# Will this change to a Trainium2 kernel pass its check?

The kernel runs 4 model parts in a row (deberta, vae, musicgen, opt350) on the 8 cores of one Trainium2 chip. It is written with Tile and Bass and kept as a source tree under src/, which a build step joins into one file. The check builds it, runs it in the instruction-level simulator with the race detector on, and compares the outputs with a reference. The source before the change passes.

## The change

~~~diff
--- a/src/common/exchange.py
+++ b/src/common/exchange.py
@@ -5,6 +5,11 @@
 from src.common.kit import CORES
 GROUP = [list(range(CORES))]
 NODE = 128
+def _route(core, xor):
+    to = get_cc_xor_peer_info(core, xor)
+    return dict(pid=to.peer_pid, routing_id=to.peer_routing_id, dma_engine_mask=to.peer_dma_mask)
+def _engines(core, xor):
+    return _route(core ^ xor, xor)["dma_engine_mask"].bit_count()
 @dataclass
 class Land:
     buf: str
@@ -39,6 +44,23 @@
         guard.__exit__(None, None, None)
         self.open()
         return tiles
+    def spread(self, name, src, senders):
+        now, tiles, (dst,), guard, cc = self.now
+        assert now == name, (now, name)
+        (sem,) = cc.sems
+        for arm in self.kit.tc.SwitchCoreId([mybir.EngineType.Pool], n=NODE):
+            rank = arm.logical % CORES
+            if rank in senders:
+                for to in set(range(CORES)) - {rank}:
+                    cc.remote_dma(dst[:, rank, :], src, remote_sem=sem, **_route(arm.logical, rank ^ to))
+                self.kit.nc.gpsimd.tensor_copy(dst[:, rank, :], src)
+            else:
+                cc.wait_entry_barrier(synchronizes=[])
+            others = [s for s in senders if s != rank]
+            cc.wait_inc(sem, sum(_engines(arm.logical, rank ^ s) for s in others), acquire=[dst])
+        guard.__exit__(None, None, None)
+        self.open()
+        return tiles
     def to_root(self, name, land, sends, gate):
         assert self.todo.pop(0) == (name, ())
         with self.kit.tc.collective(replica_groups=GROUP, shared_outs=land, sems=1, stream=name) as cc:
@@ -46,15 +68,12 @@
             for arm in self.kit.tc.SwitchCoreId([mybir.EngineType.Pool], n=NODE):
                 rank = arm.logical % CORES
                 if rank:
-                    to = get_cc_xor_peer_info(arm.logical, rank)
-                    route = dict(pid=to.peer_pid, routing_id=to.peer_routing_id, dma_engine_mask=to.peer_dma_mask)
                     for dst, src in sends(rank):
-                        order.after(self.kit, cc.remote_dma(dst, src, remote_sem=sem, **route), gate, "send to rank 0 late")
+                        dma = cc.remote_dma(dst, src, remote_sem=sem, **_route(arm.logical, rank))
+                        order.after(self.kit, dma, gate, "send to rank 0 late")
                 else:
                     cc.wait_entry_barrier(synchronizes=[])
-                    peers = range(1, CORES)
-                    engines = [get_cc_xor_peer_info(arm.logical ^ r, r).peer_dma_mask.bit_count() for r in peers]
-                    cc.wait_inc(sem, sum(e * len(sends(r)) for e, r in zip(engines, peers)), acquire=land)
+                    cc.wait_inc(sem, sum(_engines(arm.logical, r) * len(sends(r)) for r in range(1, CORES)), acquire=land)
         self.open()
 def at_root(kit, stores, gate):
     for arm in kit.tc.SwitchCoreId([mybir.EngineType.SP], n=NODE):
--- a/src/musicgen/layer.py
+++ b/src/musicgen/layer.py
@@ -1,7 +1,7 @@
 from src.common import warm
 from src.musicgen import attention, ffn
 def hand_over(kit, meanwhile):
-    (kit.state["m_odd"],) = kit.post.gather("m_odd", (kit.state["v_y1"][1::2, :], "R p c -> S p R c"))
+    (kit.state["m_odd"],) = kit.post.spread("m_odd", kit.state["v_y1"][0:64, :], (0, 1))
     meanwhile()
     warm.up(kit, "m.warm", 12)
 def run(kit, fills):
--- a/src/musicgen/plan.py
+++ b/src/musicgen/plan.py
@@ -22,7 +22,7 @@
         Buf("m_memT", (MT, 128), BF16, "v_c1", "m_self"),
         Buf("m_shift", (128,), BF16, "d_load", "m_self"),
         Buf("m_mask", (128,), BF16, "d_load", "m_self"),
-        Buf("m_odd", (8, 512), BF16, "v_qkv", "m_self"),
+        Buf("m_odd", (2, 512), BF16, "v_qkv", "m_self"),
         Buf("m_x", (D,), F32, "m_self", "m_ffn", copies=2),
         Buf("m_n", (D,), BF16, "m_self", "m_ffn"),
         Buf("m_hT", (KT, 128), BF16, "m_self", "m_ffn"),
--- a/src/vae/attention.py
+++ b/src/vae/attention.py
@@ -4,6 +4,7 @@
 from src.vae import conv
 from src.vae.config import C, KT, POS, SCALE
 from src.vae.plan import VECS
+ODD_FIRST = ((slice(0, 64), 1), (slice(64, 128), 0))
 def block(t, k, f):
     return t[:, k, 128 * f : 128 * f + 128]
 def turn_keys_weight(kit):
@@ -45,7 +46,8 @@
     warm.up(kit, "v.warm", 7, 2)
     ps = kit.bank("v.x2n", [128, C])
     for t in range(KT):
-        nc.tensor.transpose(ps[:, 128 * t : 128 * t + 128], x2[:, t, :], kit.ident32[:])
+        for rows, first in ODD_FIRST:
+            nc.tensor.transpose(ps[rows, 128 * t : 128 * t + 128], x2[:, t, first::2], kit.ident32[:])
     x2n = kit.state["v_x2n"] = kit.sb("v_x2n")
     nc.scalar.copy(x2n[:], ps[:])
     warm.up(kit, "v.warm", 7, 2)
@@ -82,8 +84,11 @@
         moved(kit, o, f, mixT, st["v_a"][:, f : f + 1], st["v_b"][:, f : f + 1])
     square(kit, st["v_wv"], mixT, valT, lambda f: 1.0, lambda f: VECS.column(kit, "b_v", f), "v.val")
     ps = kit.bank("v.wo", [128, C])
-    pairs = [(valT[:, f, :], st["v_wo"][:, f, :]) for f in range(KT)]
-    accumulate(nc, ps[:], [(kit.ones[0:1, :], st["v_bo"][0:1, :])] + pairs)
+    for i in range(KT + 1):
+        for rows, first in ODD_FIRST:
+            lhsT = valT[:, i - 1, first::2] if i else kit.ones[0:1, 0:64]
+            rhs = st["v_wo"][:, i - 1, :] if i else st["v_bo"][0:1, :]
+            nc.tensor.matmul(ps[rows, :], lhsT, rhs, start=i == 0, stop=i == KT)
     y1 = st["v_y1"] = kit.sb("v_y1")
     nc.vector.tensor_add(y1[:], ps[:], st["v_x2n"][:])
 
--- a/src/vae/layer.py
+++ b/src/vae/layer.py
@@ -9,6 +9,10 @@
     kit.state["v_land"] = land
     kit.post.to_root("y1", [land[:]], lambda r: [(land[:, r, :], y1[:])], gate)
 def store(kit, gate):
-    out, y1, land = kit.outs[1], kit.state["v_y1"], kit.state["v_land"]
-    exchange.at_root(kit, [(out[0:128, :], y1[:]), (out[128:1024, :].rearrange("(r p) c -> p r c", p=128), land[:, 1:8, :])], gate)
+    y1, land = kit.state["v_y1"], kit.state["v_land"]
+    out = kit.outs[1][:, :].rearrange("(r q two) c -> two q r c", two=2, q=64)
+    stores = []
+    for rows, first in attention.ODD_FIRST:
+        stores += [(out[first, :, 0, :], y1[rows, :]), (out[first, :, 1:8, :], land[rows, 1:8, :])]
+    exchange.at_root(kit, stores, gate)
 
~~~

## Review

The diff replaces a gather of the odd rows of v_y1 by a spread from cores 0 and 1 and regroups the rows of v_y1 by parity. This read of src/common/exchange.py asks how the existing gather and send paths wait and order their transfers.

~~~text
$ cat -n src/common/exchange.py | sed -n '1,75p'
1	from dataclasses import dataclass
2	from concourse import mybir
3	from concourse.replica_groups import get_cc_xor_peer_info
4	from src.common import order
5	from src.common.kit import CORES
6	GROUP = [list(range(CORES))]
7	NODE = 128
8	@dataclass
9	class Land:
10	    buf: str
11	    copy: int = 0
12	    shape: tuple = None
13	    rows: int = 128
14	class Post:
15	    def __init__(self, kit, meetings):
16	        self.kit, self.todo, self.now = kit, list(meetings), None
17	        self.open()
18	    def open(self):
19	        if not self.todo or not self.todo[0][1]:
20	            return
21	        name, lands = self.todo.pop(0)
22	        tiles = [self.kit.sb(l.buf, copy=l.copy, shape=l.shape) for l in lands]
23	        aps = [t[0 : l.rows] for t, l in zip(tiles, lands)]
24	        guard = self.kit.tc.collective(replica_groups=GROUP, shared_outs=aps, sems=len(aps))
25	        self.now = name, tiles, aps, guard, guard.__enter__()
26	    def gather(self, name, *parts):
27	        return self._send(name, "repeat", parts)
28	    def scatter(self, name, *parts):
29	        return self._send(name, "rearrange", parts)
30	    def _send(self, name, how, parts):
31	        now, tiles, aps, guard, cc = self.now
32	        assert now == name, (now, name)
33	        incs = [
34	            cc.remote_dma_broadcast_einops(dst, src, remote_sem=sem, **{how: pattern})
35	            for sem, dst, (src, pattern) in zip(cc.sems, aps, parts)
36	        ]
37	        for sem, inc, dst in zip(cc.sems, incs, aps):
38	            cc.wait_inc(sem, inc, acquire=[dst])
39	        guard.__exit__(None, None, None)
40	        self.open()
41	        return tiles
42	    def to_root(self, name, land, sends, gate):
43	        assert self.todo.pop(0) == (name, ())
44	        with self.kit.tc.collective(replica_groups=GROUP, shared_outs=land, sems=1, stream=name) as cc:
45	            (sem,) = cc.sems
46	            for arm in self.kit.tc.SwitchCoreId([mybir.EngineType.Pool], n=NODE):
47	                rank = arm.logical % CORES
48	                if rank:
49	                    to = get_cc_xor_peer_info(arm.logical, rank)
50	                    route = dict(pid=to.peer_pid, routing_id=to.peer_routing_id, dma_engine_mask=to.peer_dma_mask)
51	                    for dst, src in sends(rank):
52	                        order.after(self.kit, cc.remote_dma(dst, src, remote_sem=sem, **route), gate, "send to rank 0 late")
53	                else:
54	                    cc.wait_entry_barrier(synchronizes=[])
55	                    peers = range(1, CORES)
56	                    engines = [get_cc_xor_peer_info(arm.logical ^ r, r).peer_dma_mask.bit_count() for r in peers]
57	                    cc.wait_inc(sem, sum(e * len(sends(r)) for e, r in zip(engines, peers)), acquire=land)
58	        self.open()
59	def at_root(kit, stores, gate):
60	    for arm in kit.tc.SwitchCoreId([mybir.EngineType.SP], n=NODE):
61	        if arm.logical % CORES == 0:
62	            for out, src in stores:
63	                order.after(kit, kit.nc.sync.dma_start(out=out, in_=src), gate, "store late")
~~~

The old path uses one broadcast plus wait_inc on the count the call returns; to_root uses per-core arms on Pool with an explicit call of wait_entry_barrier in the receiver arm. The reader of m_odd should stand in src/musicgen/attention.py, which src/musicgen/layer.py imports. Which rows and ranks of m_odd does that reader use, and through which instructions?

~~~text
$ cat -n src/musicgen/attention.py | sed -n '1,75p'
1	from src.common import norms, warm
2	from src.common.kit import ACT, ALU, AX, BF16
3	from src.common.matmul import accumulate
4	from src.musicgen.config import EPS, KT
5	from src.musicgen.plan import VECS
6	def rows_in(kit):
7	    nc, odd = kit.nc, kit.state["m_odd"]
8	    ps = kit.bank("m.x", [128, 512])
9	    nc.tensor.matmul(ps[:], kit.ident[0:64, :], odd[0:64, 0, :], start=True, stop=False)
10	    kit.mark("m_in", nc.tensor.matmul(ps[:], kit.state["m_shift"][0:64, :], odd[0:64, 1, :], start=False, stop=True))
11	    return ps
12	def norm_T(kit, i, x, width, gain, bias):
13	    nc = kit.nc
14	    n, hT = kit.sb("m_n"), kit.sb("m_hT")
15	    norms.rows(kit, x[:, :width], n[:, :width], kit.sb("m_st", copy=i), EPS, kit.state["m_mhalf"][:])
16	    tiles = width // 128
17	    ps = [kit.bank("m.nT", [128, tiles // 2, 128], BF16, i) for i in range(2)]
18	    for k in range(tiles):
19	        nc.tensor.transpose(ps[k % 2][:, k // 2, :], n[:, 128 * k : 128 * k + 128], kit.ident[:])
20	    for k in range(KT):
21	        g, b, src = VECS.column(kit, gain, k), VECS.column(kit, bias, k), ps[k % 2][:, k % tiles // 2, :]
22	        if k % 2:
23	            nc.scalar.activation(hT[:, k, :], src, ACT.Identity, bias=b, scale=g)
24	        else:
25	            nc.vector.tensor_scalar(hT[:, k, :], src, g, b, ALU.mult, ALU.add)
26	    return hT
27	def heads(kit, w, hT, i, out, scale=None):
28	    ps = kit.bank("m.qkv", [128, 128], i=i)
29	    accumulate(kit.nc, ps[:], ((w[:, k, :], hT[:, k, :]) for k in range(KT)))
30	    if scale is None:
31	        kit.nc.scalar.copy(out[:], ps[:])
32	    else:
33	        kit.nc.vector.tensor_scalar_mul(out[:], ps[:], scale)
34	def attend(kit, i, qT, kT, v, mask, meanwhile):
35	    nc = kit.nc
36	    s = kit.bank("m.s", [128, 2, 512])
37	    scores = s[:, :, 0:128]
38	    for h in range(2):
39	        r = slice(64 * h, 64 * h + 64)
40	        nc.tensor.matmul(scores[:, h, :], qT[r, :], kT[r, :], start=True, stop=mask is None)
41	    if mask is not None:
42	        for h in range(2):
43	            nc.tensor.matmul(scores[:, h, :], kit.ident[:], mask[:], start=False, stop=True)
44	    warm.up(kit, "m.warm", 5, 2)
45	    st, prob = kit.sb("m_st", copy=2 + i), kit.sb("m_P")
46	    nc.vector.tensor_reduce(st[:, 0:2], scores, AX.X, ALU.max, negate=True)
47	    for h in range(2):
48	        nc.scalar.activation(prob[:, h, :], scores[:, h, :], ACT.Exp, bias=st[:, h : h + 1], accum_out=st[:, 2 + h : 3 + h])
49	    nc.vector.reciprocal(st[:, 4:6], st[:, 2:4])
50	    for h in range(2):
51	        nc.vector.tensor_scalar_mul(prob[:, h, :], prob[:, h, :], st[:, 4 + h : 5 + h])
52	    ps = kit.bank("m.pT", [128, 2, 128], BF16)
53	    for h in range(2):
54	        nc.tensor.transpose(ps[:, h, :], prob[:, h, :], kit.ident[:])
55	    PT = kit.sb("m_PT")
56	    nc.vector.tensor_copy(PT[:], ps[:])
57	    o = kit.bank("m.o", [128, 128])
58	    for h in range(2):
59	        nc.tensor.matmul(o[64 * h : 64 * h + 64, :], v[:, 64 * h : 64 * h + 64], PT[:, h, :], start=True, stop=True)
60	    mixT = kit.sb("m_mixT", copy=i)
61	    nc.vector.tensor_copy(mixT[:], o[:])
62	    (mixes,) = kit.post.gather(f"m_mix{i}", (mixT[:], "R p c -> S p R c"))
63	    meanwhile()
64	    warm.up(kit, "m.warm", 8, 1)
65	    return mixes
66	def project(kit, i, mixes, w, x, twice):
67	    nc = kit.nc
68	    out = kit.sb("m_x", copy=1 - i)
69	    for half in range(2):
70	        ps = kit.bank("m.wo", [128, 512], i=half)
71	        cols = slice(512 * half, 512 * half + 512)
72	        mms = accumulate(nc, ps[:], ((mixes[:, k, :], w[:, k, cols]) for k in range(KT)))
73	        if half == 0:
74	            kit.mark(f"m_mix{i}", mms[0])
75	        nc.vector.tensor_add(out[:, cols], ps[:], x[:, 0:512] if twice else x[:, cols])
~~~

odd[0:64, 0, :] and odd[0:64, 1, :] are the two ranks read, by PE matmuls at src/musicgen/attention.py lines 9 and 10, so ranks 0 and 1 suffice in content. Hazards: (a) entry barrier and semaphore of a collective with six silent cores, (b) half-bank transposes and matmuls, (c) lost synchronisation of cores. Where does the library define the collective calls?

~~~text
$ grep -rnE 'def (collective|remote_dma|remote_dma_broadcast_einops|wait_entry_barrier|wait_inc|SwitchCoreId|_?entry_barrier.*|get_cc_xor_peer_info)\b' lib/concourse
(library or docs, not printed)
~~~

Line 1108 of lib/concourse/tile.py holds remote_dma. Does it emit the entry-barrier wait itself, and on what does it depend?

~~~text
$ cat -n lib/concourse/tile.py | sed -n '1108,1187p'
(library or docs, not printed)
~~~

Line 2266 holds tc.collective. How many semaphores and barrier signals does it set up, and when is a semaphore used again?

~~~text
$ cat -n lib/concourse/tile.py | sed -n '2266,2345p'
(library or docs, not printed)
~~~

remote_dma at line 1136 carries the entry-barrier wait once, and the ready signal goes out when the collective opens. In the old gather each core's later ready signal followed data from every peer; with two senders this may be lost. How does Tile keep signals of successive barriers apart?

~~~text
$ cat -n lib/concourse/tile.py | sed -n '2345,2424p'
(library or docs, not printed)
~~~

The lines that follow hold the body of the allocator. Which barrier semaphore and which wait value does each collective take?

~~~text
$ cat -n lib/concourse/tile.py | sed -n '2425,2504p'
(library or docs, not printed)
~~~

alternate_barrier_sems and _meets_in_order look like the library's tools for signals that overtake. Where are they explained and computed?

~~~text
$ grep -rnE 'alternate_barrier_sems|_meets_in_order|_waited_on_every_path|overtak' lib/concourse/tile.py
(library or docs, not printed)
~~~

lib/concourse/tile.py lines 2363 to 2367 ask for alternating barrier semaphores where a body does not tie every core to every other; in spread only ranks 0 and 1 send, and m_odd is opened without it, so a later signal may count for an open barrier wait. Does the simulator detect such a semaphore race, and where?

~~~text
$ grep -rnE '[Ss]emaphore race|race.detect|SemaphoreRace|sem_race|different increments|could (also )?be met' lib/concourse
(library or docs, not printed)
~~~

Lines 1857 to 1920 of lib/concourse/tile.py compute the keys. Does m_odd, opened at src/common/exchange.py line 24 without a stream, share its barrier set with m_mix0?

~~~text
$ cat -n lib/concourse/tile.py | sed -n '1852,1931p'
(library or docs, not printed)
~~~

For a collective with neither alternate_barrier_sems nor an entry, the barrier key holds the groups and the stream, so m_odd and m_mix0 use one set, and lib/concourse/race_detector.pyi line 42 names a SemaphoreRace. Does the library state when an increment ahead of a peer's wait is raised?

~~~text
$ grep -rnE 'alternate_barrier_sems|sim_assert_convergent|SemaphoreRace|next barrier|counts? for the (wrong|previous)' lib/concourse
(library or docs, not printed)
~~~

The library grep gave lib/concourse/tile.py line 2571, a message on signalling the next barrier early. Does this check at closing refuse spread, whose arms each wait once, or does it cover skipped waits alone?

~~~text
$ cat -n lib/concourse/tile.py | sed -n '2528,2585p'
(library or docs, not printed)
~~~

Line 2567 of lib/concourse/tile.py refuses just a skipped entry wait, and all arms of spread wait, so the build likely accepts it. The barrier shared by m_odd and m_mix0 stays unprotected. Does the check report that race?

## Verdict

1. The change replaces the m_odd gather by sends from ranks 0 and 1; cores 2 to 7 wait for the entry barrier and the arrivals from ranks 0 and 1.
2. m_odd and m_mix0 open without a stream (exchange.py line 24), so they share one barrier set (tile.py lines 1861 to 1863). The m_mix0 ready signal waits for the core's own m_odd arrivals (tile.py 2425, 2489).
3. Before, arrivals came from all peers, each sent behind that peer's m_odd entry wait; no m_mix0 signal could reach a core still at that wait.
4. Now core 2 needs arrivals from ranks 0 and 1, nothing from core 3. Its m_mix0 signal can reach core 3 before core 3's m_odd entry wait is met and stand in for another core's missing first signal. Lines 2363 to 2367 demand alternate_barrier_sems for such bodies; spread does not pass it. The closing assertion (2567) concerns skipped waits, and no arm skips.
5. Content: rows_in reads ranks 0 and 1; y1[0:64] holds odd rows; store maps both halves back; to_root sends whole tiles. Values hold on these lines.
6. Half-bank matmuls resemble m.o; PE placement rules were not read: open, likely harmless.
7. The heaviest risk is step 4; the detector has SemaphoreRace, its rule was not read, and it likely reports it.

Forecast: semaphore race.

## The check

~~~text
tile_stack_deberta_vae_musicgen_opt350.py: 41 modules, 1756 lines
E   concourse.bass_interp.WorkerRaceCondition: Worker process crashed during simulation: 3 (exit code 1), 4 (exit code 1), 5 (exit code 1), 6 (exit code 1), 7 (exit code 1), 8 (exit code 1)
E   Worker 3 raised bass_rust.SemaphoreRace: core 3 (I-3324) increments semaphore 255:monotonic_255 from 82 to 84 and is ordered neither after Pool (I-6676)'s wait for it >= 80 nor after core 5 (I-2840) (incremented it to 66), core 3 (I-2840) (incremented it to 68), core 4 (I-2840) (incremented it to 70), core 7 (I-2840) (incremented it to 72), core 2 (I-2840) (incremented it to 74), core 1 (I-2840) (incremented it to 76), core 6 (I-2840) (incremented it to 78), core 0 (I-2840) (incremented it to 80), which that wait counted: on hardware it may land first and be what that wait saw instead.
E   (The other workers' errors are in this exception's `raised`, and on stderr.)
1 failed
~~~

## Finding the cause

The check reports a SemaphoreRace on monotonic_255 between core 3's I-3324 and the wait for at least 80. Which other errors did the remaining workers raise, and do any of them name a tile or another semaphore?

~~~text
$ grep -rnE 'raised|SemaphoreRace|RaceCondition|I-2840|I-3324|I-6676' check.log
31:bass_rust.SemaphoreRace: core 3 (I-3324) increments semaphore 255:monotonic_255 from 80 to 82 and is ordered neither after Pool (I-6650)'s wait for it >= 80 nor after core 5 (I-2840) (incremented it to 66), core 3 (I-2840) (incremented it to 68), core 4 (I-2840) (incremented it to 70), core 7 (I-2840) (incremented i
47:bass_rust.SemaphoreRace: core 3 (I-3324) increments semaphore 255:monotonic_255 from 80 to 82 and is ordered neither after Pool (I-6656)'s wait for it >= 80 nor after core 5 (I-2840) (incremented it to 66), core 3 (I-2840) (incremented it to 68), core 4 (I-2840) (incremented it to 70), core 7 (I-2840) (incremented i
63:bass_rust.SemaphoreRace: core 3 (I-3324) increments semaphore 255:monotonic_255 from 82 to 84 and is ordered neither after Pool (I-6676)'s wait for it >= 80 nor after core 5 (I-2840) (incremented it to 66), core 3 (I-2840) (incremented it to 68), core 4 (I-2840) (incremented it to 70), core 7 (I-2840) (incremented i
79:bass_rust.SemaphoreRace: core 5 (I-3324) increments semaphore 255:monotonic_255 from 82 to 84 and is ordered neither after Pool (I-6681)'s wait for it >= 80 nor after core 3 (I-2840) (incremented it to 66), core 5 (I-2840) (incremented it to 68), core 4 (I-2840) (incremented it to 70), core 7 (I-2840) (incremented i
95:bass_rust.SemaphoreRace: core 3 (I-3324) increments semaphore 255:monotonic_255 from 82 to 84 and is ordered neither after Pool (I-6668)'s wait for it >= 80 nor after core 5 (I-2840) (incremented it to 66), core 3 (I-2840) (incremented it to 68), core 4 (I-2840) (incremented it to 70), core 7 (I-2840) (incremented i
111:bass_rust.SemaphoreRace: core 3 (I-3324) increments semaphore 255:monotonic_255 from 82 to 84 and is ordered neither after Pool (I-6662)'s wait for it >= 80 nor after core 4 (I-2840) (incremented it to 66), core 5 (I-2840) (incremented it to 68), core 3 (I-2840) (incremented it to 70), core 7 (I-2840) (incremented 
125:E   concourse.bass_interp.WorkerRaceCondition: Worker process crashed during simulation: 3 (exit code 1), 4 (exit code 1), 5 (exit code 1), 6 (exit code 1), 7 (exit code 1), 8 (exit code 1)
126:E   Worker 3 raised bass_rust.SemaphoreRace: core 3 (I-3324) increments semaphore 255:monotonic_255 from 82 to 84 and is ordered neither after Pool (I-6676)'s wait for it >= 80 nor after core 5 (I-2840) (incremented it to 66), core 3 (I-2840) (incremented it to 68), core 4 (I-2840) (incremented it to 70), core 7 (I
127:E   (The other workers' errors are in this exception's `raised`, and on stderr.)
~~~

A barrier set of its own for m_odd costs further monotonic semaphores. Which rules or limits does lib/concourse/bass.py set when it allocates them?

~~~text
$ grep -rnE '_get_or_alloc_barrier_monotonic_sems|monotonic.*(limit|exhaust|run out|at most)|assert.*monotonic' lib/concourse/bass.py
(library or docs, not printed)
~~~

The patch acts where m_odd opens. What do lines 14 to 63 of the changed src/common/exchange.py hold?

~~~text
$ cat -n src/common/exchange.py | sed -n '1,64p'
1	from dataclasses import dataclass
2	from concourse import mybir
3	from concourse.replica_groups import get_cc_xor_peer_info
4	from src.common import order
5	from src.common.kit import CORES
6	GROUP = [list(range(CORES))]
7	NODE = 128
8	def _route(core, xor):
9	    to = get_cc_xor_peer_info(core, xor)
10	    return dict(pid=to.peer_pid, routing_id=to.peer_routing_id, dma_engine_mask=to.peer_dma_mask)
11	def _engines(core, xor):
12	    return _route(core ^ xor, xor)["dma_engine_mask"].bit_count()
13	@dataclass
14	class Land:
15	    buf: str
16	    copy: int = 0
17	    shape: tuple = None
18	    rows: int = 128
19	class Post:
20	    def __init__(self, kit, meetings):
21	        self.kit, self.todo, self.now = kit, list(meetings), None
22	        self.open()
23	    def open(self):
24	        if not self.todo or not self.todo[0][1]:
25	            return
26	        name, lands = self.todo.pop(0)
27	        tiles = [self.kit.sb(l.buf, copy=l.copy, shape=l.shape) for l in lands]
28	        aps = [t[0 : l.rows] for t, l in zip(tiles, lands)]
29	        guard = self.kit.tc.collective(replica_groups=GROUP, shared_outs=aps, sems=len(aps))
30	        self.now = name, tiles, aps, guard, guard.__enter__()
31	    def gather(self, name, *parts):
32	        return self._send(name, "repeat", parts)
33	    def scatter(self, name, *parts):
34	        return self._send(name, "rearrange", parts)
35	    def _send(self, name, how, parts):
36	        now, tiles, aps, guard, cc = self.now
37	        assert now == name, (now, name)
38	        incs = [
39	            cc.remote_dma_broadcast_einops(dst, src, remote_sem=sem, **{how: pattern})
40	            for sem, dst, (src, pattern) in zip(cc.sems, aps, parts)
41	        ]
42	        for sem, inc, dst in zip(cc.sems, incs, aps):
43	            cc.wait_inc(sem, inc, acquire=[dst])
44	        guard.__exit__(None, None, None)
45	        self.open()
46	        return tiles
47	    def spread(self, name, src, senders):
48	        now, tiles, (dst,), guard, cc = self.now
49	        assert now == name, (now, name)
50	        (sem,) = cc.sems
51	        for arm in self.kit.tc.SwitchCoreId([mybir.EngineType.Pool], n=NODE):
52	            rank = arm.logical % CORES
53	            if rank in senders:
54	                for to in set(range(CORES)) - {rank}:
55	                    cc.remote_dma(dst[:, rank, :], src, remote_sem=sem, **_route(arm.logical, rank ^ to))
56	                self.kit.nc.gpsimd.tensor_copy(dst[:, rank, :], src)
57	            else:
58	                cc.wait_entry_barrier(synchronizes=[])
59	            others = [s for s in senders if s != rank]
60	            cc.wait_inc(sem, sum(_engines(arm.logical, rank ^ s) for s in others), acquire=[dst])
61	        guard.__exit__(None, None, None)
62	        self.open()
63	        return tiles
64	    def to_root(self, name, land, sends, gate):
~~~

All six worker errors in check.log name monotonic_255, so one fault explains them; the lines of the allocator's limits were not opened and stay open. Does a stream of its own for m_odd, as to_root has, clear the race?

The message names monotonic_255: I-3324 of core 3 or 5 is ordered neither after a Pool wait for 80 nor after the eight I-2840 increments, which lead from 64 to 80 in steps of 2. I-2840 is likely the m_odd ready signal and I-3324 that of m_mix0; src/common/exchange.py line 29 opens both without a stream, so they share the barrier semaphore. In spread (lines 53 to 60), set off by hand_over in src/musicgen/layer.py, a core of rank 2 to 7 needs arrivals from ranks 0 and 1 before it signals m_mix0, whether or not another silent core has met its m_odd entry wait. The early signal can therefore replace a missing first one. The old gather needed arrivals from all peers, each sent behind that wait. The patch gives m_odd a stream, hence a barrier set, of its own.

~~~diff
--- a/src/common/exchange.py
+++ b/src/common/exchange.py
@@ -16,6 +16,7 @@
     copy: int = 0
     shape: tuple = None
     rows: int = 128
+    stream: str = None
 class Post:
     def __init__(self, kit, meetings):
         self.kit, self.todo, self.now = kit, list(meetings), None
@@ -26,7 +27,7 @@
         name, lands = self.todo.pop(0)
         tiles = [self.kit.sb(l.buf, copy=l.copy, shape=l.shape) for l in lands]
         aps = [t[0 : l.rows] for t, l in zip(tiles, lands)]
-        guard = self.kit.tc.collective(replica_groups=GROUP, shared_outs=aps, sems=len(aps))
+        guard = self.kit.tc.collective(replica_groups=GROUP, shared_outs=aps, sems=len(aps), stream=lands[0].stream)
         self.now = name, tiles, aps, guard, guard.__enter__()
     def gather(self, name, *parts):
         return self._send(name, "repeat", parts)
--- a/src/schedule.py
+++ b/src/schedule.py
@@ -13,7 +13,7 @@
     *((f"v_gn{i}", [Land("v_all", i, (8, 4, 4))]) for i in (0, 1)),
     ("v_gn2", [Land("v_all", 2, (8, 4, 2)), Land("v_xs")]),
     ("y0", ()),
-    ("m_odd", [Land("m_odd", rows=64)]),
+    ("m_odd", [Land("m_odd", rows=64, stream="m_odd")]),
     ("m_mix0", [Land("m_mixes", 0)]),
     ("m_mix1", [Land("m_mixes", 1)]),
     ("y1", ()),
~~~

The check likely passes: the m_odd barrier semaphore is raised by one signal per core, so no m_mix0 signal can meet its wait, and the default stream keeps bodies that tie all cores. The local copy and the half-bank matmuls remain unproven risks.

~~~text
tile_stack_deberta_vae_musicgen_opt350.py: 41 modules, 1757 lines
Relative error of output 0 in the simulator: 3.256e-03
Relative error of output 1 in the simulator: 4.112e-03
Relative error of output 2 in the simulator: 4.833e-03
Relative error of output 3 in the simulator: 1.130e-02
1 passed
~~~

The fix was run again with one part left out at a time (lines of the changed kernel):
- src/common/exchange.py:19: needed; without it: E   TypeError: common_exchange__Land.__init__() got an unexpected keyword argument 'stream'
- src/common/exchange.py:29: needed; without it: E   concourse.bass_interp.WorkerRaceCondition: Worker process crashed during simulation: 3 (exit code 1), 4 (exit code 1), 5 (exit code 1), 6 (exit code 1), 7 (exit code 1), 8 (exit code 1)
- src/schedule.py:16: needed; without it: E   concourse.bass_interp.WorkerRaceCondition: Worker process crashed during simulation: 3 (exit code 1), 4 (exit code 1), 5 (exit code 1), 6 (exit code 1), 7 (exit code 1), 8 (exit code 1)

## Why

In src/common/exchange.py, spread sends m_odd from ranks 0 and 1 alone, while m_odd and m_mix0 were both opened without a stream, hence on one barrier semaphore. A core of rank 2 to 7 could thus signal m_mix0 while another of them still stood at its m_odd entry wait. The check raised SemaphoreRace on monotonic_255: I-3324 of core 3 was not ordered after the Pool wait for 80. With stream="m_odd" the check passed; without the stream at line 29 or at src/schedule.py line 16 workers 3 to 8 crashed again with WorkerRaceCondition. That I-3324 is the m_mix0 signal is likely, not printed.

In these runs the two-sender m_odd failed on the barrier semaphore shared with m_mix0 and held on its own, while the all-to-all gather before the change held on the shared one.

Read before the verdict: src/common/exchange.py:1-75, src/musicgen/attention.py:1-75, lib/concourse/tile.py:1108-1187, lib/concourse/tile.py:2266-2345, lib/concourse/tile.py:2345-2424, lib/concourse/tile.py:2425-2504, lib/concourse/tile.py:1852-1931, lib/concourse/tile.py:2528-2585.
